# Will this change to a Trainium2 kernel pass its check?

The kernel runs 3 model parts in a row (f5, fnetb, gmlpl) on the 8 cores of one Trainium2 chip. It is written with Tile and Bass and kept as a source tree under src/, which a build step joins into one file. The check builds it, runs it in the instruction-level simulator with the race detector on, and compares the outputs with a reference. The source before the change passes.

## The change

~~~diff
--- a/src/fnetb/ffn.py
+++ b/src/fnetb/ffn.py
@@ -2,7 +2,7 @@
 from src.fnetb.config import HALF_D, KD, KF, MINE
 ALU, ACTF = mybir.AluOpType, mybir.ActivationFunctionType
 def up(nc, arena, s, f, consts, i, marks):
-    bias, hidden = (f.bu0, f.bu1)[i], []
+    bias, hidden = f.bu[i], []
     for g in range(4):
         out = arena.bank(2 + g, 3 * MINE)
         for c in range(3):
--- a/src/fnetb/layer.py
+++ b/src/fnetb/layer.py
@@ -2,10 +2,10 @@
 from src.common.warm import warm
 from src.fnetb import ffn, mix, norm1
 from src.fnetb.config import EPS, WARM_END, WARM_NORM
-def run(nc, arena, s, f, cols, consts, i):
+def run(nc, arena, s, f, cols, consts, i, stream):
     x, x_own = f.x[i], (f.xp, f.x2)[i]
     norm = Norm(nc, s, EPS, f.stats[:, :, :], f.mv[:, :], f.rstd[:, :], consts.minus_half[:, :])
-    turned = mix.over_tokens(nc, arena, s, f, x)
+    turned = mix.over_tokens(nc, arena, s, f, x, stream)
     read = mix.over_features(nc, arena, s, f, x_own, turned, norm)
     warm(nc, arena, consts, 2, WARM_NORM)
     marks, res = norm1.first_norm(nc, arena, s, f, cols, consts, i, norm)
@@ -13,7 +13,7 @@
     ffn.down(nc, arena, s, f, i, hidden, read, res)
     s.up("pe", warm(nc, arena, consts, 2, WARM_END[i]))
     s.keep(x[:, :, :], f.ct[:, :, :, :], f.uT[:, :, :], f.cosd[:, :, :], f.sind[:, :, :], x_own[:, :], f.xT[:, :, :], *f.up[i].all(), *f.down[i].all(),
-           (f.bu0, f.bu1)[i][:, :], f.hT[:, :, :], cols.cols[:, :], consts.all[:, :], consts.ones[:, :], *arena.banks(*range(8)), by="pe act dve")
-    s.keep(f.z[:, :], f.zn[:, :], f.res[:, :], f.stats[:, :, :], f.mv[:, :], f.rstd[:, :], f.nbias[:, :], (f.ga0, f.ga1)[i][:, :], (f.bab0, f.bab1)[i][:, :],
+           f.bu[i][:, :], f.hT[:, :, :], cols.cols[:, :], consts.all[:, :], consts.ones[:, :], *arena.banks(*range(8)), by="pe act dve")
+    s.keep(f.z[:, :], f.zn[:, :], f.res[:, :], f.stats[:, :, :], f.mv[:, :], f.rstd[:, :], f.nbias[:, :], f.ga[:, :], f.bab[:, :],
            consts.minus_half[:, :], by="act dve pool")
 
--- a/src/fnetb/loads.py
+++ b/src/fnetb/loads.py
@@ -9,9 +9,4 @@
 def weights(f, ins, i):
     table = [(dst[:, :, :], chunks(ins["fnetb_" + n])) for n, dst in (("cos_d", f.cosd), ("sin_d", f.sind))] if i == 0 else []
     return table + f.up[i].loads(ins[f"fnetb_w_m{i}up"]) + f.down[i].loads(ins[f"fnetb_w_m{i}down"])
-def vectors(f, ins, i):
-    names = {"ga": "g_a", "ba": "b_a", "gb": "g_b", "bb": "b_b"}
-    out = [(getattr(f, f"{v}{i}")[:, :], ins[f"fnetb_{n}{i}"].partition_broadcast(128)) for v, n in names.items()]
-    out.append((getattr(f, f"bd{i}")[:, :], ins[f"fnetb_b_m{i}down"].partition_broadcast(128)))
-    return out + [((f.bu0, f.bu1)[i][:, :], ins[f"fnetb_b_m{i}up"].unsqueeze(0))]
 
--- a/src/fnetb/mix.py
+++ b/src/fnetb/mix.py
@@ -1,13 +1,15 @@
 from concourse import mybir
 from src.fnetb.config import HALF_D, KD, MINE, SLOTS
 ALU = mybir.AluOpType
-def over_tokens(nc, arena, s, f, x):
+def over_tokens(nc, arena, s, f, x, stream):
     marks = []
     for k in range(KD):
         out = arena.bank(k, 2 * MINE)
         for j in range(SLOTS):
             last = nc.tensor.matmul(out, x[:, j, k * 128 : (k + 1) * 128], f.ct[:, j, :, :], start=j == 0, stop=j == SLOTS - 1)
         done = s.up("pe", last)
+        if k == 0:
+            stream.step(nc.tensor)
         if k % 2:
             s.wait(nc.vector, done)
             marks.append(s.up("dve", nc.vector.tensor_copy(f.uT[:, k, :], out)))
--- a/src/fnetb/norm1.py
+++ b/src/fnetb/norm1.py
@@ -23,8 +23,7 @@
             else:
                 s.wait(nc.scalar, turned)
                 marks.append(s.up("act", nc.scalar.activation(f.xT[:, k, :], src, ACTF.Identity, bias=b, scale=g)))
-    ga, bab = (f.ga0, f.ga1)[i], (f.bab0, f.bab1)[i]
     s.wait(nc.gpsimd, *scaled)
-    s.wait(nc.gpsimd, s.up("pool", nc.gpsimd.tensor_tensor(f.res[:, :], f.zn[:, :], ga[:, :], ALU.mult)))
-    return marks, s.up("pool", nc.gpsimd.tensor_tensor(f.res[:, :], f.res[:, :], bab[:, :], ALU.add))
+    s.wait(nc.gpsimd, s.up("pool", nc.gpsimd.tensor_tensor(f.res[:, :], f.zn[:, :], f.ga[:, :], ALU.mult)))
+    return marks, s.up("pool", nc.gpsimd.tensor_tensor(f.res[:, :], f.res[:, :], f.bab[:, :], ALU.add))
 
--- a/src/fnetb/norm2.py
+++ b/src/fnetb/norm2.py
@@ -2,23 +2,24 @@
 from src.common.norm import Norm
 from src.fnetb.config import EPS, HALF_D
 ALU = mybir.AluOpType
-def second_norm(nc, s, f, consts, i, out16):
+def second_norm(nc, s, f, consts, i, out16, stream):
     norm = Norm(nc, s, EPS, f.stats2[:, :, :], f.mv2[:, :], f.rstd2[:, :], consts.minus_half[:, :])
     for h in range(2):
         at = slice(h * HALF_D, (h + 1) * HALF_D)
         s.wait(nc.vector, s.up("dve", nc.vector.tensor_tensor(f.z[:, at], f.z[:, at], f.recv[h][:, :], ALU.add)))
         norm.part(h, f.z[:, at])
+        if h == 1:
+            stream.step(nc.vector)
     norm.finish()
-    gb, bb = (f.gb0, f.gb1)[i], (f.bb0, f.bb1)[i]
     s.wait(nc.vector, norm.ready)
     for h in range(2):
         at = slice(h * HALF_D, (h + 1) * HALF_D)
-        s.wait(nc.vector, s.up("dve", nc.vector.scalar_tensor_tensor(f.z[:, at], f.z[:, at], f.mv2[:, 0:1], gb[:, at], ALU.subtract, ALU.mult)))
-        last = s.up("dve", nc.vector.scalar_tensor_tensor(out16[:, at], f.z[:, at], f.rstd2[:, :], bb[:, at], ALU.mult, ALU.add), *((out16,) if i == 0 else ()))
-    s.keep(f.recv[0][:, :], f.recv[1][:, :], f.stats2[:, :, :], f.mv2[:, :], f.rstd2[:, :], consts.minus_half[:, :], f.z[:, :], gb[:, :], bb[:, :], by="dve pool")
+        s.wait(nc.vector, s.up("dve", nc.vector.scalar_tensor_tensor(f.z[:, at], f.z[:, at], f.mv2[:, 0:1], f.gb[:, at], ALU.subtract, ALU.mult)))
+        last = s.up("dve", nc.vector.scalar_tensor_tensor(out16[:, at], f.z[:, at], f.rstd2[:, :], f.bb[:, at], ALU.mult, ALU.add), *((out16,) if i == 0 else ()))
+    s.keep(f.recv[0][:, :], f.recv[1][:, :], f.stats2[:, :, :], f.mv2[:, :], f.rstd2[:, :], consts.minus_half[:, :], f.z[:, :], f.gb[:, :], f.bb[:, :], by="dve pool")
     if i == 0:
         s.wait(nc.gpsimd, last)
         s.wait(nc.gpsimd, s.up("pool", nc.gpsimd.tensor_scalar(f.x2[:, :], f.z[:, :], f.rstd2[:, :], None, ALU.mult)))
-        s.up("pool", nc.gpsimd.tensor_tensor(f.x2[:, :], f.x2[:, :], bb[:, :], ALU.add), f.x2[:, :])
+        s.up("pool", nc.gpsimd.tensor_tensor(f.x2[:, :], f.x2[:, :], f.bb[:, :], ALU.add), f.x2[:, :])
     return last
 
--- a/src/fnetb/plan.py
+++ b/src/fnetb/plan.py
@@ -11,16 +11,15 @@
         self.up = [Cols(arena, region, f"fn_up{i}", [128, KD, HALF_FF], 2) for i, region in enumerate((first, second))]
         self.down = [Rows(arena, region, f"fn_down{i}", [128, KF, D], 2) for i, region in enumerate((first, second))]
         lay(Region(*zones["fnet"]), ct_rows=([128, 2, SLOTS * 128], BF16), ct_turn=([128, 2, SLOTS, 128], BF16))
-        rows = {f"{v}{i}": ([128, D], BF16) for i in (0, 1) for v in ("ga", "ba", "gb", "bb", "bd")}
-        lay(Region(*zones["proj"]), **rows)
+        lay(Region(*zones["proj"]), rows=([1, 5 * D], BF16), ga=([128, D], BF16), gb=([128, D], BF16), bb=([128, D], BF16))
         lay(Region(*zones["act"]), x0=([128, SLOTS, D], BF16), uT=([128, KD, 2 * MINE], BF16), z=([128, D], F32), zn=([128, D], BF16),
             xT=([128, KD, MINE], BF16), hT=([128, KF, MINE], BF16), part0=([128, HALF_D], BF16), part1=([128, HALF_D], BF16),
             recv0=([128, HALF_D], BF16), recv1=([128, HALF_D], BF16), res=([128, D], F32))
-        lay(Region(*zones["front"]), bu0=([1, HALF_FF], BF16), bu1=([1, HALF_FF], BF16), x2=([128, D], F32), bab0=([128, D], F32), bab1=([128, D], F32),
+        lay(Region(*zones["front"]), bu0=([1, HALF_FF], BF16), bu1=([1, HALF_FF], BF16), x2=([128, D], F32), bab=([128, D], F32), spare=([128, D], F32),
             nx16=([128, D], BF16), xp=([128, D], BF16), x1=([128, SLOTS, D], BF16))
         lay(Region(*zones["small"]), stats=([128, 2, 6], F32), mv=([128, 2], F32), rstd=([128, 1], F32), nbias=([128, 1], F32),
             stats2=([128, 2, 6], F32), mv2=([128, 2], F32), rstd2=([128, 1], F32))
         self.ct = arena.place("fn_ct", zones["ct"][0], [128, SLOTS, 2, MINE], BF16)
-        self.x = (self.x0, self.x1)
+        self.x, self.bu = (self.x0, self.x1), (self.bu0, self.bu1)
         self.part, self.recv = (self.part0, self.part1), (self.recv0, self.recv1)
 
--- /dev/null
+++ b/src/fnetb/vectors.py
@@ -0,0 +1,21 @@
+from src.fnetb.config import D, HALF_D
+ROWS = ("g_a", "b_a", "b_down", "g_b", "b_b")
+def load(f, ins, i):
+    names = [f"fnetb_b_m{i}down" if r == "b_down" else f"fnetb_{r}{i}" for r in ROWS]
+    rows = [(f.rows[:, n * D : (n + 1) * D], ins[name].unsqueeze(0)) for n, name in enumerate(names)]
+    return rows + [(f.bu[i][:, :], ins[f"fnetb_b_m{i}up"].unsqueeze(0))]
+def spread(nc, arena, s, f, consts):
+    read = []
+    for n, (dst, parts) in enumerate(((f.ga, (0,)), (f.bab, (1, 2)), (f.gb, (3,)), (f.bb, (4,)))):
+        pair = 2 + 2 * (n % 2)
+        if n >= 2:
+            s.wait(nc.tensor, read[n - 2])
+        for h in range(2):
+            for part in parts:
+                at = part * D + h * HALF_D
+                last = nc.tensor.matmul(arena.bank(pair + h, HALF_D), consts.ones[0:1, :], f.rows[:, at : at + HALF_D], start=part == parts[0], stop=part == parts[-1])
+        s.wait(nc.scalar, s.up("pe", last))
+        src = arena.psum[pair // 2][:, :].rearrange("p (h c) -> p h c", h=2)[:, :, 0:HALF_D]
+        read.append(s.up("act", nc.scalar.copy(dst[:, :].rearrange("p (h c) -> p h c", h=2), src), dst[:, :]))
+    s.keep(f.rows[:, :], consts.ones[:, :], *arena.banks(2, 4), by="pe act")
+
--- a/src/schedule.py
+++ b/src/schedule.py
@@ -9,7 +9,7 @@
 from src.f5.config import BLOCK, CORES, D, FF, OWN
 from src.f5.plan import Buffers
 from src.fnetb import layer as fnet
-from src.fnetb import loads, norm2
+from src.fnetb import loads, norm2, vectors
 from src.fnetb.plan import Buffers as FnetBuffers
 from src.gmlpl import gate, total
 from src.gmlpl import norm as gm_norm
@@ -41,18 +41,16 @@
         at += n
 def blocks_of(out, rows, n):
     return [(out[256 * (n - 1 - k) : 256 * (n - k), :].rearrange("(c i) d -> c i d", i=BLOCK), rows[:, BLOCK * k : BLOCK * (k + 1), :]) for k in range(n)]
-def gmlp_loads(nc, stream, g, ins, pid):
+def gmlp_loads(stream, g, ins, me):
     w = ins["gmlpl_w_in0"]
-    nc.gpsimd.dma_start(out=g.w_v[:, :, :], in_=chunks(w[:, bass.ds(pid * MINE + 3072, MINE)]))
-    nc.gpsimd.dma_start(out=g.w_u[:, :, :], in_=chunks(w[:, bass.ds(pid * MINE, MINE)]))
-    nc.gpsimd.dma_start(out=g.bv[:, :], in_=ins["gmlpl_b_in0"][bass.ds(pid * MINE + 3072, MINE)].unsqueeze(0))
     wp = ins["gmlpl_w_pos0"].rearrange("(c u q) t -> u c q t", c=8, u=2)
     bp = ins["gmlpl_b_pos0"].rearrange("(c u q) o -> o u c q", c=8, u=2)
-    stream.load([(g.w_out[:, :, :], chunks(ins["gmlpl_w_out0"]))])
-    stream.load([(g.wp_rows[:, u, :], wp[u]) for u in range(2)])
-    stream.load([(g.bpos[:, u * 128 : (u + 1) * 128], bp[:, u]) for u in range(2)])
+    stream.together([(g.wp_rows[:, u, :], wp[u]) for u in range(2)])
+    stream.load([(g.w_v[:, :, :], chunks(w[:, bass.ds(me * MINE + 3072, MINE)])), (g.w_u[:, :, :], chunks(w[:, bass.ds(me * MINE, MINE)]))])
+    stream.load([(g.bv[:, :], ins["gmlpl_b_in0"][bass.ds(me * MINE + 3072, MINE)].unsqueeze(0))])
     stream.load([(dst[:, :], ins["gmlpl_" + n].partition_broadcast(128)) for n, dst in (("g_s0", g.gs), ("b_s0", g.bs))])
-    stream.load([(g.bout[:, :], ins["gmlpl_b_out0"].unsqueeze(0))])
+    stream.together([(g.bpos[:, u * 128 : (u + 1) * 128], bp[:, u]) for u in range(2)])
+    stream.load([(g.w_out[:, :, :], chunks(ins["gmlpl_w_out0"])), (g.bout[:, :], ins["gmlpl_b_out0"].unsqueeze(0))])
 def run(tc, ins, outs):
     nc = tc.nc
     ins = {k: v[(slice(None),) * len(v.shape)] for k, v in ins.items()}
@@ -70,8 +68,8 @@
     scratch = nc.dram_tensor("gate_rows", [48, 128], F32)
     y0 = nc.dram_tensor("y0_rows", [CORES, OWN, D], BF16)
     y1 = nc.dram_tensor("y1_rows", [CORES, 64, 768], BF16)
-    pid = nc.gpsimd.partition_id()
     me = nc.sync.partition_id()
+    weights = [loads.weights(f, ins, i) for i in range(2)]
     with tc.manual_schedule(engines=set(ORDERED)):
         first_loads(stream, b, f, early, cols, consts, ins, nc, me)
         with open_to(tc, b.mod[:, :, :]) as cc:
@@ -86,44 +84,49 @@
             f5_rows(stream, b, ins)
             modulate.gates(nc, b, scratch)
             stream.hold()
-            stream.load(b.w_down.loads(ins["f5_w_down"]) + loads.weights(f, ins, 0)[0:1])
+            stream.load(b.w_down.loads(ins["f5_w_down"]) + weights[0][0:1])
             with sections.open("attention", "pe act dve") as s:
                 attention.attend(nc, arena, b, consts, s)
             scatter_columns(cc, b.mixR, b.mixT)
         with open_to(tc, f.x0[:, :, :], f.xp[64:, :], y0[:, :, :], sems=3) as cc:
             with sections.open("tail", "pe act dve pool") as s:
                 tail.run(nc, arena, s, b, consts, stream)
+            stream.together(vectors.load(f, ins, 0))
             to_sibling(tc, cc, [(f.xp[64:, :], b.y[0:64, 0:768])], 1)
             share_tokens(cc, f.x0, b.y[0:64, 0:768], block=True)
             to_first(tc, cc, lambda r: y0[r, :, :], b.y[:, :], 2)
-        nc.gpsimd.tensor_copy(f.xp[0:64, :], b.y[0:64, 0:768])
-        stream.load(loads.weights(f, ins, 0)[1:4])
-        stream.load(loads.vectors(f, ins, 0))
-        stream.load(loads.weights(f, ins, 0)[4:])
-        nc.gpsimd.tensor_tensor(f.bab0[:, :], f.ba0[:, :], f.bd0[:, :], mybir.AluOpType.add)
-        stream.load(loads.weights(f, ins, 1))
-        stream.load(loads.vectors(f, ins, 1))
+        nc.vector.tensor_copy(f.xp[0:64, :], b.y[0:64, 0:768])
+        with sections.open("vectors0", "pe act") as s:
+            vectors.spread(nc, arena, s, f, consts)
+        stream.together(vectors.load(f, ins, 1))
+        stream.hold()
+        stream.load(weights[0][1:])
+        stream.hold(2)
+        stream.load(weights[1][0:1])
         for i in range(2):
             with open_to(tc, f.recv0[:, :], f.recv1[:, :], sems=2, tied=False) as cc:
                 with sections.open(f"fnet{i}", "pe act dve pool") as s:
-                    fnet.run(nc, arena, s, f, cols, consts, i)
+                    fnet.run(nc, arena, s, f, cols, consts, i, stream)
                 for h in range(2):
                     to_sibling(tc, cc, [(f.recv[h][0:64, :], f.part[h][64:, :]), (f.recv[h][64:, :], f.part[h][0:64, :])], h)
             if i == 0:
                 with open_to(tc, f.x1[:, :, :]) as cc:
                     with sections.open("between", "dve pool") as s:
-                        norm2.second_norm(nc, s, f, consts, 0, f.nx16[:, :])
+                        norm2.second_norm(nc, s, f, consts, 0, f.nx16[:, :], stream)
                     share_tokens(cc, f.x1, f.nx16[0:64, :])
-                nc.gpsimd.tensor_tensor(f.bab1[:, :], f.ba1[:, :], f.bd1[:, :], mybir.AluOpType.add)
-                gmlp_loads(nc, stream, g, ins, pid)
+                with sections.open("vectors1", "pe act") as s:
+                    vectors.spread(nc, arena, s, f, consts)
+                stream.hold()
+                stream.load(weights[1][1:])
+                gmlp_loads(stream, g, ins, me)
                 stored_by_first(tc, blocks_of(outs[0], y0, 3))
-                with sections.open("wpos", "pe dve pool") as s:
-                    gm_tables.token_weights(nc, arena, s, g, consts, 7)
         with open_to(tc, g.xall[:, :, :], y1[:, :, :], sems=2) as cc:
             with sections.open("own", "dve pool") as s:
-                gm_norm.own_rows(nc, s, g, consts, norm2.second_norm(nc, s, f, consts, 1, g.xcat[:, 0:768]))
+                gm_norm.own_rows(nc, s, g, consts, norm2.second_norm(nc, s, f, consts, 1, g.xcat[:, 0:768], stream))
             gather_halves(cc, g.xall, g.xn[:, :], block=True)
             to_first(tc, cc, lambda r: y1[r, :, :], g.xcat[0:64, 0:768], 1)
+        with sections.open("wpos", "pe dve pool") as s:
+            gm_tables.token_weights(nc, arena, s, g, consts, 7)
         with open_to(tc, g.vall[:, :, :]) as cc:
             with sections.open("project", "pe act dve") as s:
                 gm_project.run(nc, arena, s, g, cols, consts)
~~~

## Review

The diff replaces broadcast vector loads by row loads plus a matmul spread, and threads a stream object with step, hold and together through the layers. Which files does src/ hold?

~~~text
$ wc -l src/*
    1 src/NAME
  206 src/build.py
   33 src/common/arena.py
   20 src/common/columns.py
   46 src/common/consts.py
   42 src/common/exchange.py
   24 src/common/norm.py
   26 src/common/pieces.py
   40 src/common/section.py
   28 src/common/stream.py
    5 src/common/warm.py
   85 src/f5/attention.py
    8 src/f5/config.py
   35 src/f5/ffn.py
   42 src/f5/front.py
   29 src/f5/ln1.py
   29 src/f5/modulate.py
   27 src/f5/norm2.py
   30 src/f5/oproj.py
   31 src/f5/plan.py
   97 src/f5/project.py
   24 src/f5/rope.py
   14 src/f5/tail.py
    6 src/fnetb/config.py
   31 src/fnetb/ffn.py
   18 src/fnetb/layer.py
   16 src/fnetb/loads.py
   31 src/fnetb/mix.py
   29 src/fnetb/norm1.py
   23 src/fnetb/norm2.py
   25 src/fnetb/plan.py
   15 src/fnetb/tables.py
    6 src/gmlpl/config.py
   52 src/gmlpl/gate.py
   15 src/gmlpl/norm.py
   16 src/gmlpl/plan.py
   49 src/gmlpl/project.py
   21 src/gmlpl/tables.py
   19 src/gmlpl/total.py
   15 src/main.py
  142 src/schedule.py
 1451 total
~~~

The listing shows 41 entries, with src/common/stream.py at 28 lines and src/schedule.py at 142. What do hold, step, load and together in src/common/stream.py do, on which queue and semaphore?

~~~text
$ cat -n src/common/stream.py | sed -n '1,28p'
1	RING = 8
2	class Stream:
3	    def __init__(self, tc):
4	        self.tc, self.n = tc, 0
5	        self.ring = [tc.alloc_semaphore(f"load_{i}") for i in range(RING)]
6	        self.pace, self.steps = tc.alloc_semaphore("pace"), 0
7	    def load(self, loads, queue=None):
8	        queue = queue or self.tc.nc.sync
9	        for dst, src in loads:
10	            sem = self.ring[self.n % RING]
11	            with self.tc.tile_critical(name=f"load_{self.n}", done={(sem, 16): [dst.tensor.ap()]}):
12	                queue.dma_start(out=dst, in_=src).then_inc(sem, 16)
13	            self.n += 1
14	    def together(self, loads):
15	        sem = self.ring[self.n % RING]
16	        whole = {dst.tensor.name: dst.tensor.ap() for dst, _ in loads}
17	        with self.tc.tile_critical(name=f"load_{self.n}", done={(sem, 16 * len(loads)): list(whole.values())}):
18	            for dst, src in loads:
19	                self.tc.nc.sync.dma_start(out=dst, in_=src).then_inc(sem, 16)
20	        self.n += 1
21	    def step(self, engine):
22	        engine.nop().then_inc(self.pace, 1)
23	        self.steps += 1
24	    def hold(self, ahead=1):
25	        with self.tc.tile_critical(name=f"hold_{self.steps + ahead}", done={}):
26	            self.tc.nc.sync.wait_ge(self.pace, self.steps + ahead)
27	def chunks(w):
28	    return w.rearrange("(k p) n -> p k n", p=128)
~~~

The diff shows that run in src/schedule.py joins the phases. What is the order of loads, sections and exchanges in its run before the change?

~~~text
$ cat -n src/schedule.py | sed -n '1,80p'
1	from concourse import bass, mybir
2	from src.common.arena import BF16, F32, Arena, Region
3	from src.common.columns import Columns
4	from src.common.consts import Consts
5	from src.common.exchange import gather_columns, gather_halves, open_to, scatter_columns, scatter_rows, share_tokens, stored_by_first, to_first, to_sibling
6	from src.common.section import Sections
7	from src.common.stream import Stream, chunks
8	from src.f5 import attention, front, modulate, project, tail
9	from src.f5.config import BLOCK, CORES, D, FF, OWN
10	from src.f5.plan import Buffers
11	from src.fnetb import layer as fnet
12	from src.fnetb import loads, norm2
13	from src.fnetb.plan import Buffers as FnetBuffers
14	from src.gmlpl import gate, total
15	from src.gmlpl import norm as gm_norm
16	from src.gmlpl import project as gm_project
17	from src.gmlpl import tables as gm_tables
18	from src.gmlpl.config import MINE
19	from src.gmlpl.plan import Buffers as GmlpBuffers
20	ORDERED = (mybir.EngineType.PE, mybir.EngineType.Activation, mybir.EngineType.DVE, mybir.EngineType.Pool, mybir.EngineType.SP)
21	K = 1024
22	ZONES = dict(ffn=(0, 64 * K), fnet=(64 * K, 54 * K), proj=(118 * K, 16 * K), front=(134 * K, 49 * K), f5=(183 * K, 15 * K + 512), small=(198 * K + 512, 512), const=(199 * K, 5 * K), ct=(204 * K, 2 * K), act=(158 * K, 25 * K))
23	def first_loads(stream, b, f, early, cols, consts, ins, nc, me):
24	    x = [(dst, chunks(ins["f5_x"][256 * (2 - i) : 256 * (3 - i), :])) for i, dst in enumerate(b.x.all())]
25	    cs = [(b.cs[:, i, 2 * a : 2 * a + 2, :], chunks(ins["f5_" + n][256 * (2 - a) : 256 * (3 - a), :])) for i, n in enumerate(("cos", "sin")) for a in range(3)]
26	    names = [("b_q", "f5_b_q"), ("b_k", "f5_b_k")] + [(f"{v}_a{i}", f"fnetb_{v}_a{i}") for i in (0, 1) for v in "gb"] + [("g_g", "gmlpl_g_a0"), ("g_b", "gmlpl_b_a0")]
27	    stream.load([*consts.early(nc), x[0]])
28	    stream.together([early.load("cond", ins["f5_cond"][0, :]), early.load("b_mod", ins["f5_b_mod"])])
29	    stream.load([x[1]])
30	    stream.together(cs)
31	    stream.load([*b.w_mod.loads(ins["f5_w_mod"]), x[2]])
32	    stream.together([cols.load(name, ins[src]) for name, src in names] + [cols.load("b_u", ins["gmlpl_b_in0"][bass.ds(me * MINE, MINE)])])
33	    stream.together(loads.token_tables(f, ins, me, 2 * (me // 2) + (me + 1) % 2))
34	    stream.load([(dst[:, :, :], chunks(ins["f5_w_" + n])) for n, dst in (("q", b.wq), ("k", b.wk), ("v", b.wv))])
35	    stream.load([(b.bv[:, :], ins["f5_b_v"].partition_broadcast(128)), *consts.late(nc)])
36	    stream.together([(b.x_own[BLOCK * i : BLOCK * (i + 1), :], ins["f5_x"][bass.ds(me * BLOCK + 256 * (2 - i), BLOCK), :]) for i in range(3)])
37	def f5_rows(stream, b, ins):
38	    at = 0
39	    for w, n in (("b_up", FF), ("b_o", D), ("b_down", D)):
40	        stream.load([(b.rows[:, at : at + n], ins["f5_" + w].unsqueeze(0))])
41	        at += n
42	def blocks_of(out, rows, n):
43	    return [(out[256 * (n - 1 - k) : 256 * (n - k), :].rearrange("(c i) d -> c i d", i=BLOCK), rows[:, BLOCK * k : BLOCK * (k + 1), :]) for k in range(n)]
44	def gmlp_loads(nc, stream, g, ins, pid):
45	    w = ins["gmlpl_w_in0"]
46	    nc.gpsimd.dma_start(out=g.w_v[:, :, :], in_=chunks(w[:, bass.ds(pid * MINE + 3072, MINE)]))
47	    nc.gpsimd.dma_start(out=g.w_u[:, :, :], in_=chunks(w[:, bass.ds(pid * MINE, MINE)]))
48	    nc.gpsimd.dma_start(out=g.bv[:, :], in_=ins["gmlpl_b_in0"][bass.ds(pid * MINE + 3072, MINE)].unsqueeze(0))
49	    wp = ins["gmlpl_w_pos0"].rearrange("(c u q) t -> u c q t", c=8, u=2)
50	    bp = ins["gmlpl_b_pos0"].rearrange("(c u q) o -> o u c q", c=8, u=2)
51	    stream.load([(g.w_out[:, :, :], chunks(ins["gmlpl_w_out0"]))])
52	    stream.load([(g.wp_rows[:, u, :], wp[u]) for u in range(2)])
53	    stream.load([(g.bpos[:, u * 128 : (u + 1) * 128], bp[:, u]) for u in range(2)])
54	    stream.load([(dst[:, :], ins["gmlpl_" + n].partition_broadcast(128)) for n, dst in (("g_s0", g.gs), ("b_s0", g.bs))])
55	    stream.load([(g.bout[:, :], ins["gmlpl_b_out0"].unsqueeze(0))])
56	def run(tc, ins, outs):
57	    nc = tc.nc
58	    ins = {k: v[(slice(None),) * len(v.shape)] for k, v in ins.items()}
59	    outs = [v[:, :] for v in outs]
60	    arena = Arena(nc, 206 * K)
61	    const = Region(*ZONES["const"])
62	    consts = Consts(arena, const)
63	    early = Columns(arena, const, "early", [("cond", 8), ("b_mod", 6)])
64	    parts = [("b_q", 1), ("b_k", 1)] + [(f"{v}_a{i}", 6) for i in (0, 1) for v in "gb"]
65	    cols = Columns(arena, const, "vectors", parts + [("g_g", 8), ("g_b", 8), ("b_u", 3)])
66	    b = Buffers(arena, ZONES)
67	    f = FnetBuffers(arena, ZONES)
68	    g = GmlpBuffers(arena, ZONES, 36 * K)
69	    sections, stream = Sections(tc), Stream(tc)
70	    scratch = nc.dram_tensor("gate_rows", [48, 128], F32)
71	    y0 = nc.dram_tensor("y0_rows", [CORES, OWN, D], BF16)
72	    y1 = nc.dram_tensor("y1_rows", [CORES, 64, 768], BF16)
73	    pid = nc.gpsimd.partition_id()
74	    me = nc.sync.partition_id()
75	    with tc.manual_schedule(engines=set(ORDERED)):
76	        first_loads(stream, b, f, early, cols, consts, ins, nc, me)
77	        with open_to(tc, b.mod[:, :, :]) as cc:
78	            with sections.open("front", "pe act dve pool") as s:
79	                front.run(nc, arena, s, b, f, consts, early, cols)
80	            gather_columns(cc, b.mod, b.mod_own)
~~~

The listing shows src/schedule.py with 142 lines. What do lines 80 to 142 do from f5_rows to the last output?

~~~text
$ cat -n src/schedule.py | sed -n '80,142p'
80	            gather_columns(cc, b.mod, b.mod_own)
81	        with open_to(tc, b.mixR[:, :, :]) as cc:
82	            stream.hold()
83	            stream.load(b.w_o.loads(ins["f5_w_o"]) + b.w_up.loads(ins["f5_w_up"]))
84	            with sections.open("project", "pe act dve pool") as s:
85	                project.run(nc, arena, s, b, cols, consts, stream)
86	            f5_rows(stream, b, ins)
87	            modulate.gates(nc, b, scratch)
88	            stream.hold()
89	            stream.load(b.w_down.loads(ins["f5_w_down"]) + loads.weights(f, ins, 0)[0:1])
90	            with sections.open("attention", "pe act dve") as s:
91	                attention.attend(nc, arena, b, consts, s)
92	            scatter_columns(cc, b.mixR, b.mixT)
93	        with open_to(tc, f.x0[:, :, :], f.xp[64:, :], y0[:, :, :], sems=3) as cc:
94	            with sections.open("tail", "pe act dve pool") as s:
95	                tail.run(nc, arena, s, b, consts, stream)
96	            to_sibling(tc, cc, [(f.xp[64:, :], b.y[0:64, 0:768])], 1)
97	            share_tokens(cc, f.x0, b.y[0:64, 0:768], block=True)
98	            to_first(tc, cc, lambda r: y0[r, :, :], b.y[:, :], 2)
99	        nc.gpsimd.tensor_copy(f.xp[0:64, :], b.y[0:64, 0:768])
100	        stream.load(loads.weights(f, ins, 0)[1:4])
101	        stream.load(loads.vectors(f, ins, 0))
102	        stream.load(loads.weights(f, ins, 0)[4:])
103	        nc.gpsimd.tensor_tensor(f.bab0[:, :], f.ba0[:, :], f.bd0[:, :], mybir.AluOpType.add)
104	        stream.load(loads.weights(f, ins, 1))
105	        stream.load(loads.vectors(f, ins, 1))
106	        for i in range(2):
107	            with open_to(tc, f.recv0[:, :], f.recv1[:, :], sems=2, tied=False) as cc:
108	                with sections.open(f"fnet{i}", "pe act dve pool") as s:
109	                    fnet.run(nc, arena, s, f, cols, consts, i)
110	                for h in range(2):
111	                    to_sibling(tc, cc, [(f.recv[h][0:64, :], f.part[h][64:, :]), (f.recv[h][64:, :], f.part[h][0:64, :])], h)
112	            if i == 0:
113	                with open_to(tc, f.x1[:, :, :]) as cc:
114	                    with sections.open("between", "dve pool") as s:
115	                        norm2.second_norm(nc, s, f, consts, 0, f.nx16[:, :])
116	                    share_tokens(cc, f.x1, f.nx16[0:64, :])
117	                nc.gpsimd.tensor_tensor(f.bab1[:, :], f.ba1[:, :], f.bd1[:, :], mybir.AluOpType.add)
118	                gmlp_loads(nc, stream, g, ins, pid)
119	                stored_by_first(tc, blocks_of(outs[0], y0, 3))
120	                with sections.open("wpos", "pe dve pool") as s:
121	                    gm_tables.token_weights(nc, arena, s, g, consts, 7)
122	        with open_to(tc, g.xall[:, :, :], y1[:, :, :], sems=2) as cc:
123	            with sections.open("own", "dve pool") as s:
124	                gm_norm.own_rows(nc, s, g, consts, norm2.second_norm(nc, s, f, consts, 1, g.xcat[:, 0:768]))
125	            gather_halves(cc, g.xall, g.xn[:, :], block=True)
126	            to_first(tc, cc, lambda r: y1[r, :, :], g.xcat[0:64, 0:768], 1)
127	        with open_to(tc, g.vall[:, :, :]) as cc:
128	            with sections.open("project", "pe act dve") as s:
129	                gm_project.run(nc, arena, s, g, cols, consts)
130	            gather_columns(cc, g.vall, g.vst)
131	        with open_to(tc, g.recv0[:, :], g.recv1[:, :], sems=2) as cc:
132	            with sections.open("gate", "pe act dve pool") as s:
133	                gate.run(nc, arena, s, g, consts)
134	            for u in range(2):
135	                scatter_rows(cc, g.recv[u][:, :], g.part[u][:, :], u)
136	        with open_to(tc, g.y2[:, :, :]) as cc:
137	            with sections.open("total", "pe act dve") as s:
138	                total.run(nc, arena, s, g, consts)
139	            stored_by_first(tc, blocks_of(outs[1], y1, 2))
140	            to_first(tc, cc, lambda r: g.y2[16 * r : 16 * r + 16, :, :], g.y[:, :, :])
141	        dst = outs[2].rearrange("(c u q) d -> u c q d", c=8, u=2)
142	        stored_by_first(tc, [(dst[u], g.y2[:, u, :]) for u in range(2)])
~~~

The listing shows src/common/section.py at 40 lines, where s.up, s.wait and s.keep likely live. How do they order instructions and how does a section close?

~~~text
$ cat -n src/common/section.py | sed -n '1,40p'
1	from contextlib import contextmanager
2	LINES = ("pe", "act", "dve", "pool", "dma")
3	class Section:
4	    def __init__(self, sems):
5	        self.sems, self.count, self.done, self.kept = sems, dict.fromkeys(sems, 0), {}, []
6	    def up(self, line, ins, *final):
7	        step = 16 if line == "dma" else 1
8	        self.count[line] += step
9	        ins.then_inc(self.sems[line], step)
10	        mark = (self.sems[line], self.count[line])
11	        if final:
12	            self.done.setdefault(mark, []).extend(final)
13	        return mark
14	    def wait(self, engine, *marks):
15	        for mark in marks:
16	            if mark is not None:
17	                engine.wait_ge(*mark)
18	    def keep(self, *tensors, by):
19	        self.kept.append((tensors, by))
20	    def close(self):
21	        for line, n in self.count.items():
22	            if n:
23	                self.done.setdefault((self.sems[line], n), [])
24	        for tensors, by in self.kept:
25	            for line in by.split():
26	                self.done[(self.sems[line], self.count[line])].extend(tensors)
27	class Sections:
28	    def __init__(self, tc):
29	        self.tc, self.turn = tc, dict.fromkeys(LINES, 0)
30	        self.sems = {line: [tc.alloc_semaphore(f"{line}_{i}") for i in range(2)] for line in LINES}
31	    @contextmanager
32	    def open(self, name, lines):
33	        sems = {}
34	        for line in lines.split():
35	            sems[line] = self.sems[line][self.turn[line] % 2]
36	            self.turn[line] += 1
37	        s = Section(sems)
38	        with self.tc.tile_critical(name=name, done=s.done):
39	            yield s
40	            s.close()
~~~

Sections alternate two semaphores per line and declare tensors with marks; Stream.hold declares an empty done map and waits on pace for an absolute count. How do exchanges block or tie the engines?

~~~text
$ cat -n src/common/exchange.py | sed -n '1,42p'
1	from contextlib import contextmanager
2	from concourse import mybir
3	from concourse.replica_groups import get_cc_xor_peer_info
4	GROUP = [list(range(8))]
5	NODE = 128
6	@contextmanager
7	def open_to(tc, *outs, sems=1, tied=True):
8	    with tc.collective(replica_groups=GROUP, shared_outs=list(outs), sems=sems, alternate_barrier_sems=not tied) as cc:
9	        yield cc
10	def broadcast(cc, every, mine, slot=0, block=False, **pattern):
11	    inc = cc.remote_dma_broadcast_einops(every, mine, remote_sem=cc.sems[slot], **pattern)
12	    cc.wait_inc(cc.sems[slot], inc, acquire=[every], block_collective=block)
13	def gather_columns(cc, every, mine, slot=0):
14	    broadcast(cc, every[:, :, :], mine[:, :], slot, repeat="R p f -> S p R f")
15	def scatter_columns(cc, every, mine, slot=0):
16	    broadcast(cc, every[:, :, :], mine[:, :], slot, rearrange="R p (S a) -> S p R a")
17	def share_tokens(cc, x, mine, slot=0, block=False):
18	    broadcast(cc, x[:, :, :], mine, slot, block, repeat="R (j p) f -> S (R p) j f", sizes={"p": 16})
19	def gather_halves(cc, every, mine, slot=0, block=False):
20	    broadcast(cc, every[:, :, :], mine, slot, block, repeat="R (u q) f -> S (R q) u f", sizes={"q": 16})
21	def scatter_rows(cc, recv, part, slot=0):
22	    broadcast(cc, recv, part, slot, rearrange="R (S q) f -> S (R q) f")
23	def to_sibling(tc, cc, moves, slot=0):
24	    for arm in tc.SwitchCoreId([mybir.EngineType.Pool], n=NODE):
25	        peer = get_cc_xor_peer_info(arm.logical, 1)
26	        for out, src in moves:
27	            cc.remote_dma(out, src, remote_sem=cc.sems[slot], pid=peer.peer_pid, routing_id=peer.peer_routing_id, dma_engine_mask=peer.peer_dma_mask)
28	    inc = len(moves) * bin(peer.peer_dma_mask).count("1")
29	    cc.wait_inc(cc.sems[slot], inc, acquire=[out for out, _ in moves])
30	def to_first(tc, cc, every, mine, slot=0):
31	    for arm in tc.SwitchCoreId([mybir.EngineType.Pool], n=NODE):
32	        rank = arm.logical % 8
33	        peer = get_cc_xor_peer_info(arm.logical, rank)
34	        cc.remote_dma(every(rank), mine, remote_sem=cc.sems[slot], pid=peer.peer_pid, routing_id=peer.peer_routing_id, dma_engine_mask=peer.peer_dma_mask)
35	        if rank == 0:
36	            peers = [get_cc_xor_peer_info(arm.logical + r, r) for r in range(8)]
37	            cc.wait_inc(cc.sems[slot], sum(bin(p.peer_dma_mask).count("1") for p in peers), acquire=[every(r) for r in range(8)])
38	def stored_by_first(tc, moves):
39	    for arm in tc.SwitchCoreId([mybir.EngineType.SP], n=NODE):
40	        if arm.logical % 8 == 0:
41	            for out, src in moves:
42	                tc.nc.sync.dma_start(out=out, in_=src)
~~~

The zones dictionary at src/schedule.py line 22 gives proj 118 K to 134 K and front 134 K to 183 K. Which f5 tensors occupy the bytes of rows, ga, gb, bb and bab until the tail?

~~~text
$ cat -n src/f5/plan.py | sed -n '1,31p'
1	from src.common.arena import BF16, F32, Region
2	from src.common.pieces import Cols, Rows
3	from src.f5.config import D, E, FF, KD, KF, KT, OWN, T
4	class Buffers:
5	    def __init__(self, arena, zones):
6	        def lay(region, **tensors):
7	            for name, (shape, dtype) in tensors.items():
8	                setattr(self, name, arena.place("f5_" + name, region.take(shape, dtype), shape, dtype))
9	        def rest(region):
10	            return Region(region.next, region.end - region.next)
11	        region = Region(*zones["ffn"])
12	        self.w_up = Cols(arena, region, "f5_w_up", [128, KD, FF], 4)
13	        self.w_down = Rows(arena, region, "f5_w_down", [128, KF, D], 4)
14	        self.w_o = Rows(arena, Region(*zones["proj"]), "f5_w_o", [128, KD, D], 2)
15	        front = Region(*zones["front"])
16	        lay(front, wq=([128, KD, 128], BF16), wk=([128, KD, 128], BF16), wv=([128, KD, 128], BF16), hT=([128, KD, T], BF16))
17	        region = rest(front)
18	        self.x = Rows(arena, region, "f5_x", [128, KT, D], 3)
19	        self.w_mod = Rows(arena, region, "f5_w_mod", [128, KD, 768], 2)
20	        lay(rest(front), qraw=([128, T], BF16), kraw=([128, T], BF16), rot=([128, T], BF16), rot2=([128, T], BF16),
21	            q0=([128, T], BF16), q1=([128, T], BF16), k0=([128, T], BF16), k1=([128, T], BF16),
22	            v=([128, KT, 2, E + 1], BF16), pT=([128, 2, KT, T // 2], BF16),
23	            mix=([128, KT, 128], BF16), mixT=([128, T], BF16), mixR=([128, KD, OWN], BF16))
24	        lay(rest(front), hidT=([128, KF, OWN], BF16), y=([OWN, D], BF16))
25	        lay(Region(*zones["front"]), rows=([1, FF + 2 * D], BF16), x1=([OWN, D], F32), xn1=([OWN, D], BF16), h2T=([128, KD, OWN], BF16))
26	        lay(Region(zones["fnet"][0] + 4096, 3072), cos2=([128, KT, 128], BF16), sin2=([128, KT, 128], BF16))
27	        lay(Region(*zones["f5"]), cs=([128, 2, KT, 32], BF16), cosT=([128, T], BF16), sinT=([128, T], BF16),
28	            x_own=([OWN, D], BF16), gates=([OWN, 2, D], F32), bv=([128, 128], BF16),
29	            nbias=([128, KT, 1], F32), mod_own=([128, 6], F32), mod=([128, 8, 6], F32), modT=([48, 128], F32),
30	            silu=([128, 8], F32), silu16=([128, 8], BF16), stats=([128, KT, 2, 6], F32), mv=([128, KT, 2], F32),
31	            rstd=([128, KT, 1], F32), negmax16=([128, 2 * KT], BF16), rsum=([128, 3, 1], F32))
~~~

Each hazard to check: pace counts of the new steps against hold targets; rows, ga, gb and bb sharing bytes with f5 w_o; PSUM banks 2 to 5; SP blocked by hold before stores. The zones and placements need numbers for D, KD, KF, MINE and SLOTS. What does src/fnetb/config.py set, including WARM_NORM and WARM_END?

~~~text
$ grep -rnE = src/fnetb/config.py
1:T, D, FF, LAYERS = 512, 768, 3072, 2
2:MINE, HALF_FF = 128, FF // 2
3:KD, KF, SLOTS = D // 128, HALF_FF // 128, T // MINE
4:EPS = 1e-6
5:HALF_D = D // 2
6:WARM_NORM, WARM_END = 14, (66, 66)
~~~

Pace steps stand in f5 files as well, since tail.run and project.run take stream. Which lines in src/f5 call step, and on which engine?

~~~text
$ grep -rnE stream src/f5
src/f5/tail.py:5:def run(nc, arena, s, b, consts, stream):
src/f5/tail.py:7:    ready = oproj.project_out(nc, arena, s, b, consts, norm, stream)
src/f5/project.py:9:def hidden(nc, arena, s, b, stream):
src/f5/project.py:12:    stream.step(nc.vector)
src/f5/project.py:80:def run(nc, arena, s, b, cols, consts, stream):
src/f5/project.py:82:    marks = hidden(nc, arena, s, b, stream)
src/f5/oproj.py:14:def project_out(nc, arena, s, b, consts, norm, stream):
src/f5/oproj.py:21:            stream.step(nc.tensor)
~~~

A step on the tensor engine stands at src/f5/oproj.py line 21. How many times does project_out step, and where do its waits and PSUM banks lie?

~~~text
$ cat -n src/f5/oproj.py | sed -n '1,30p'
1	from concourse import mybir
2	from src.common.warm import warm
3	from src.f5.config import D, FF, KD, OWN, WARM_NORM
4	ALU = mybir.AluOpType
5	def rows_times(nc, out, at, lhsT, rhs, n, bias, ones, wait=None):
6	    for k in range(n):
7	        if wait:
8	            wait(k)
9	        nc.tensor.matmul(out, lhsT(k), rhs(k)[:, at], start=k == 0, stop=False)
10	    return nc.tensor.matmul(out, ones[0:1, 0:OWN], bias[:, at], start=False, stop=True)
11	def gated(nc, s, out, psum, gate, add):
12	    s.wait(nc.vector, s.up("dve", nc.vector.tensor_tensor(gate, psum, gate, ALU.mult)))
13	    return s.up("dve", nc.vector.tensor_tensor(out, gate, add, ALU.add))
14	def project_out(nc, arena, s, b, consts, norm, stream):
15	    halves = []
16	    for h in range(2):
17	        at = slice(h * 512, (h + 1) * 512)
18	        out = arena.bank(h, 512, rows=OWN)
19	        halves.append(s.up("pe", rows_times(nc, out, at, lambda k: b.mixR[:, k, :], lambda k: b.w_o[k], KD, b.rows[:, FF : FF + D], consts.ones)))
20	        if h == 0:
21	            stream.step(nc.tensor)
22	    warm(nc, arena, consts, 4, WARM_NORM)
23	    marks = []
24	    for h in range(2):
25	        at = slice(h * 512, (h + 1) * 512)
26	        s.wait(nc.vector, halves[h])
27	        marks.append(gated(nc, s, b.x1[:, at], arena.bank(h, 512, rows=OWN), b.gates[:, 0, at], b.x_own[:, at]))
28	        s.wait(nc.vector, marks[h])
29	        norm.part(h, b.x1[:, at])
30	    return marks
~~~

The change adds a step inside mix.over_tokens and calls over_features next. What do lines 1 to 31 of src/fnetb/mix.py do before the change?

~~~text
$ cat -n src/fnetb/mix.py | sed -n '1,31p'
1	from concourse import mybir
2	from src.fnetb.config import HALF_D, KD, MINE, SLOTS
3	ALU = mybir.AluOpType
4	def over_tokens(nc, arena, s, f, x):
5	    marks = []
6	    for k in range(KD):
7	        out = arena.bank(k, 2 * MINE)
8	        for j in range(SLOTS):
9	            last = nc.tensor.matmul(out, x[:, j, k * 128 : (k + 1) * 128], f.ct[:, j, :, :], start=j == 0, stop=j == SLOTS - 1)
10	        done = s.up("pe", last)
11	        if k % 2:
12	            s.wait(nc.vector, done)
13	            marks.append(s.up("dve", nc.vector.tensor_copy(f.uT[:, k, :], out)))
14	        else:
15	            s.wait(nc.scalar, done)
16	            marks.append(s.up("act", nc.scalar.copy(f.uT[:, k, :], out)))
17	    return marks
18	def over_features(nc, arena, s, f, x_own, marks, norm):
19	    for h in range(2):
20	        at = slice(h * HALF_D, (h + 1) * HALF_D)
21	        out = arena.bank(6 + h, HALF_D)
22	        for k in range(KD):
23	            if h == 0:
24	                s.wait(nc.tensor, marks[k])
25	            for part, table in enumerate((f.cosd, f.sind)):
26	                last = nc.tensor.matmul(out, f.uT[:, k, part * MINE : (part + 1) * MINE], table[:, k, at], start=k + part == 0, stop=k == KD - 1 and part == 1)
27	        s.wait(nc.vector, s.up("pe", last))
28	        read = s.up("dve", nc.vector.tensor_tensor(f.z[:, at], out, x_own[:, at], ALU.add))
29	        s.wait(nc.vector, read)
30	        norm.part(h, f.z[:, at])
31	    return read
~~~

The increments 3 PE, 4 DVE, 5 PE look ordered, while SP wait 4 (hold 2) is unordered with 5. Does tail.run list w_o and f5 rows, whose bytes the new loads reuse?

~~~text
$ cat -n src/f5/tail.py | sed -n '1,14p'
1	from src.common.norm import Norm
2	from src.f5 import ffn, norm2, oproj
3	from src.common.warm import warm
4	from src.f5.config import EPS, OWN, WARM_END
5	def run(nc, arena, s, b, consts, stream):
6	    norm = Norm(nc, s, EPS, b.stats[0:OWN, 0, :, :], b.mv[0:OWN, 0, :], b.rstd[0:OWN, 0, :], consts.minus_half[0:OWN, :])
7	    ready = oproj.project_out(nc, arena, s, b, consts, norm, stream)
8	    marks = norm2.second_norm(nc, arena, s, b, consts, norm, ready)
9	    hidden = ffn.up(nc, arena, s, b, consts, marks)
10	    ffn.down(nc, arena, s, b, consts, hidden, ready)
11	    s.up("pe", warm(nc, arena, consts, 4, WARM_END))
12	    s.keep(b.mixR[:, :, :], *b.w_o.all(), *b.w_up.all(), *b.w_down.all(), b.rows[:, :], b.x1[:, :], b.xn1[:, :], b.h2T[:, :, :], b.hidT[:, :, :],
13	           b.x_own[:, :], b.y[:, :], b.gates[:, :, :], b.mod[:, :, :], consts.all[:, :], consts.ones[:, :], *arena.banks(*range(8)), by="pe act dve")
14	    s.keep(b.stats[:, :, :, :], b.mv[:, :, :], b.rstd[:, :, :], b.nbias[:, :, :], consts.minus_half[:, :], by="pe act dve pool")
~~~

tail.run lines 12 to 13 keep w_o, rows, h2T, y and all banks on pe, act and dve, so the reused bytes are guarded. The detector's semaphore rule was not read and stays open. Does the changed kernel pass the check?

## Verdict

1. The change replaces broadcast loads by rows, spread through PE and ACT, adds pace steps and holds, moves gMLP loads to SP and wpos later.
2. Bytes: rows (7680) plus ga, gb, bb (3 x 1536) fill 12288 of 16384 in proj, over w_o. tail.py lines 12-13 keep w_o and b.rows. The spare tensor preserves the xp and x1 offsets. Closed.
3. Reused vectors: layer.py and norm2.py keep ga, bab, gb, bb, and spread keeps rows, so later writes wait for readers. Closed.
4. Banks: spread alternates 2-3 and 4-5; n >= 2 waits read[n-2]; the tail and fnet sections keep all eight.
5. Blocking: project and oproj make pace 2, so the holds wait 3, 4, 5. PE step 3 needs x0 and ct, DVE step 4 needs weights[0], PE step 5 needs x1 and layer 1 rows. SP issues the loads of weights[0] and of the layer 1 rows before the respective hold. No cycle found.
6. Semaphore race weighs most: step 4 follows fnet0's PE marks; step 5 follows x1, whose broadcast needs nx16 written after step 4. Increments are thus ordered. Wait 4 is unordered with step 5, but a ge wait stays true. The detector's rule was not read, so this stays open, judged harmless.

Forecast: passes.

## The check

~~~text
tile_stack_f5_fnetb_gmlpl.py: 40 modules, 1305 lines
Relative error of output 0 in the simulator: 2.446e-03
Relative error of output 1 in the simulator: 4.562e-03
Relative error of output 2 in the simulator: 6.102e-03
1 passed
~~~

## What the pass rests on

The check printed a pass with relative errors of 2.446e-03, 4.562e-03 and 6.102e-03, so the verdict held. The spread in src/fnetb/vectors.py reuses banks 2 to 5 in one section. Is line 12 of that file the wait that keeps PE off banks the scalar engine still reads?

In spread, the third and fourth vectors (n = 2, 3) go to the bank pairs that n = 0 and n = 1 used. Lines 11 and 12 of src/fnetb/vectors.py make PE wait for the scalar copy read[n - 2] before its matmuls overwrite that pair. No other wait on PE stands in spread, so without these lines the matmuls of n = 2 are unordered with the scalar copy of n = 0 out of banks 2 and 3. The race detector should report two engines on one bank.

~~~diff
--- a/src/fnetb/vectors.py
+++ b/src/fnetb/vectors.py
@@ -8,8 +8,6 @@
     read = []
     for n, (dst, parts) in enumerate(((f.ga, (0,)), (f.bab, (1, 2)), (f.gb, (3,)), (f.bb, (4,)))):
         pair = 2 + 2 * (n % 2)
-        if n >= 2:
-            s.wait(nc.tensor, read[n - 2])
         for h in range(2):
             for part in parts:
                 at = part * D + h * HALF_D
~~~

data race: the build succeeds, then the race detector raises a RaceCondition, likely PsumBankConflict, in section vectors0 between a PE matmul of n = 2 and the scalar copy of n = 0 on bank 2 or 3.

~~~text
tile_stack_f5_fnetb_gmlpl.py: 40 modules, 1303 lines
E   concourse.bass_interp.WorkerRaceCondition: Worker process crashed during simulation: 1 (exit code 1), 2 (exit code 1), 3 (exit code 1), 4 (exit code 1), 5 (exit code 1), 6 (exit code 1), 7 (exit code 1), 8 (exit code 1)
E   Worker 1 raised bass_rust.PsumBankConflict: PSUM bank conflict (core 0): PE WRITE(banks1) and the earlier Activation READ(banks1) both use PSUM bank 2, partitions 0-31, and nothing orders them: the earlier instruction is Activation instruction #55 and engine PE is only synchronized with Activation instructions through #54. Two engines may not access one 2048-byte PSUM bank within the same 32-partition quadrant at the same time, reads included and whether or not their bytes overlap (here partitions 0-127 on Activation and 0-127 on PE): the bank is one single-ported RAM per partition and the hardware does not arbitrate. On trn2 the NEFF runs to completion and NRT reports TRAINIUM_NC_ERROR_TYPE_PSUM_COLLISION (NRT_EXEC_COMPLETED_WITH_ERR, code 1004), a colliding read can return corrupted data and a colliding Activation or DVE write is mostly dropped; measured for every pairing of a PE write, an Activation read or write and a DVE read or write in one block, clean across quadrants and across banks. Order the two with a semaphore wait, or put them on different banks. (neuron-cc's sched
E   Prior Instruction I-1899 : ACT TensorCopy wait:S[DMAHW1_88]>=16 out=[dt.bfloat16@timed_kernel/fn_ga_175_set:[[768, 128], [1, 768]]] in=[dt.float32@banks1_set:[[1024, 128], [512, 2], [1, 384]]]  update:S[act_0]++1 layer=timed_kernel
E   Current Instruction I-1906 :  PE Matmult out=[dt.float32@banks1_set:[[1024, 128], [1, 384]]] in=[dt.bfloat16@timed_kernel/fn_rows_174_set+2304:[[3840, 1], [1, 384]], dt.bfloat16@timed_kernel/ones_97_set:[[128, 1], [1, 128]]] start_tensor_calc=True stop_tensor_calc=True tile_size=(32, 128) tile_position=(0, 0)  layer=timed_kernel
E   Prior READ AP: PhysicalAccessPattern(ap=[[1024, 128], [512, 2], [1, 384]], offset=0, dtype=dt.float32, dynamic_ap_info=None, memref='banks1', memsetref='banks1_set', shape_register=None, bass_ap=None)
E   Current WRITE AP: PhysicalAccessPattern(ap=[[1024, 128], [1, 384]], offset=0, dtype=dt.float32, dynamic_ap_info=None, memref='banks1', memsetref='banks1_set', shape_register=None, bass_ap=None)
E   Prior Instruction Traceback:
E     File "test_sim_stack_f5_fnetb_gmlpl.py", line 1161, in test_tile_stack_f5_fnetb_gmlpl
E       _rtest()
E     File "test_sim_stack_f5_fnetb_gmlpl.py", line 867, in test_tile_stack_f5_fnetb_gmlpl
E       _ret = tile_stack_f5_fnetb_gmlpl_kernel(tc, ins, outs)
E     File "src/main.py:15, in tile_stack_f5_fnetb_gmlpl_kernel
E       schedule__run(tc, ins, outs)
E     File "src/schedule.py:100, in schedule__run
E       fnetb_vectors__spread(nc, arena, s, f, consts)
E     File "src/fnetb/vectors.py:17, in fnetb_vectors__spread
E       read.append(s.up("act", nc.scalar.copy(dst[:, :].rearrange("p (h c) -> p h c", h=2), src), dst[:, :]))
E   Current Instruction Traceback:
E     File "test_sim_stack_f5_fnetb_gmlpl.py", line 1161, in test_tile_stack_f5_fnetb_gmlpl
E       _rtest()
E     File "test_sim_stack_f5_fnetb_gmlpl.py", line 867, in test_tile_stack_f5_fnetb_gmlpl
E       _ret = tile_stack_f5_fnetb_gmlpl_kernel(tc, ins, outs)
E     File "src/main.py:15, in tile_stack_f5_fnetb_gmlpl_kernel
E       schedule__run(tc, ins, outs)
E     File "src/schedule.py:100, in schedule__run
E       fnetb_vectors__spread(nc, arena, s, f, consts)
E     File "src/fnetb/vectors.py:14, in fnetb_vectors__spread
E       last = nc.tensor.matmul(arena.bank(pair + h, fnetb_config__HALF_D), consts.ones[0:1, :], f.rows[:, at : at + fnetb_config__HALF_D], start=part == parts[0], stop=part == parts[-1])
E   (The other workers' errors are in this exception's `raised`, and on stderr.)
1 failed
~~~

## Why

In src/fnetb/vectors.py, spread sends four vectors through two pairs of PSUM banks, 2 and 3, then 4 and 5. For n = 2 and 3, PE waits on read[n - 2], the mark of the ACT copy out of the pair about to be rewritten. The changed kernel passed. With only that wait removed, the check failed with PsumBankConflict: on bank 2, PE's matmul for f.gb was not ordered behind the ACT copy into f.ga. That run isolates this wait alone. The runs do not isolate the pace holds, the reuse of f.rows, the layout in the proj zone or the moved wpos section. In these runs, rewriting a bank within one section failed when nothing ordered PE's write behind the earlier ACT read, and held when a wait ordered them.

Read before the verdict: src/common/stream.py:1-28, src/schedule.py:1-80, src/schedule.py:80-142, src/common/section.py:1-40, src/common/exchange.py:1-42, src/f5/plan.py:1-31, src/f5/oproj.py:1-30, src/fnetb/mix.py:1-31, src/f5/tail.py:1-14.
